# Will this change to a Trainium2 kernel pass its check?

The kernel runs 3 model parts in a row (bitnet, griffin, tinyllama) on the 8 cores of one Trainium2 chip. It is written with Tile and Bass and kept as a source tree under src/, which a build step joins into one file. The check builds it, runs it in the instruction-level simulator with the race detector on, and compares the outputs with a reference. The source before the change passes.

## The change

~~~diff
--- a/src/common/exchange.py
+++ b/src/common/exchange.py
@@ -1,18 +1,41 @@
 from contextlib import contextmanager
-from src.common.base import GROUP
+from concourse.replica_groups import get_cc_xor_peer_info
+from concourse import mybir
+from src.common.base import GROUP, RANKS
 GATHER = "R p c -> S p R c"
 GATHER_TOKENS = "R p t c -> S p t R c"
 GATHER_ROWS = "R p c -> S (R p) c"
 class Exchange:
-    def __init__(self, cc):
-        self.cc, self.used = cc, 0
+    def __init__(self, k, cc):
+        self.k, self.cc, self.used = k, cc, 0
+    def _next(self):
+        self.used += 1
+        return self.cc.sems[self.used - 1]
     def gather(self, dst, src, pattern=GATHER, **sizes):
-        sem = self.cc.sems[self.used]
-        self.used += 1
+        sem = self._next()
         inc = self.cc.remote_dma_broadcast_einops(dst, src, remote_sem=sem, repeat=pattern, sizes=sizes or None)
         self.cc.wait_inc(sem, inc, acquire=[dst])
+    def to_first(self, whole, pairs):
+        sem, pool = self._next(), [mybir.EngineType.Pool]
+        for arm in self.k.tc.SwitchCoreId(pool):
+            rank = arm.logical % RANKS
+            if rank:
+                to = get_cc_xor_peer_info(arm.logical, rank, node_id_4=arm.node_id_4)
+                for slot, source in pairs:
+                    self.cc.remote_dma(
+                        slot(rank),
+                        source,
+                        remote_sem=sem,
+                        pid=to.peer_pid,
+                        routing_id=to.peer_routing_id,
+                        dma_engine_mask=to.peer_dma_mask,
+                    )
+            else:
+                peers = (get_cc_xor_peer_info(arm.logical + r, r, node_id_4=arm.node_id_4) for r in range(1, RANKS))
+                engines = sum(bin(peer.peer_dma_mask).count("1") for peer in peers)
+                self.cc.wait_inc(sem, engines * len(pairs), acquire=[whole])
 @contextmanager
-def exchange(k, outs, gathers=None, stream=None):
-    with k.tc.collective(replica_groups=GROUP, shared_outs=[o[:] for o in outs], sems=gathers or len(outs), stream=stream) as cc:
-        yield Exchange(cc)
+def exchange(k, outs, gathers=None):
+    with k.tc.collective(replica_groups=GROUP, shared_outs=[o[:] for o in outs], sems=gathers or len(outs)) as cc:
+        yield Exchange(k, cc)
 
--- a/src/griffin/result.py
+++ b/src/griffin/result.py
@@ -1,5 +1,4 @@
 from src.common.base import P
-from src.common.exchange import GATHER_TOKENS
 from src.common.transpose import evacuate, transpose
 from src.griffin.config import OWN, TOKENS
 def turn_output(k, y):
@@ -11,7 +10,8 @@
         evacuate(k, mine[:n, t, :].rearrange("t (p i) -> t i p", i=2), ps[:n, 0:OWN].rearrange("t (i p) -> t i p", i=2))
     return mine
 def send(k, ex, out, mine):
-    ex.gather(out[:], mine[:], GATHER_TOKENS)
+    k.nc.vector.tensor_copy(out[:, :, 0, :], mine[:])
+    ex.to_first(out[:], [(lambda r, t=t: out[:, t, r, :], mine[:, t, :]) for t in range(2)])
 def store(k, every):
     for t, (t0, n) in enumerate(TOKENS):
         k.nc.sync.dma_start(out=k.outs[1][t0 : t0 + n, :], in_=every[:n, t, :, :].rearrange("p r c -> p (r c)"))
~~~

## Review

The change replaces the all-to-all gather in result.py by sends to the first core of each group, and drops the stream argument of exchange. Where in src are exchange, Exchange, stream, send and store used?

~~~text
$ grep -rnE 'exchange\(|Exchange|stream=|result|\.gather\(|SwitchCoreId|remote_dma|store\(|send\(' src
src/griffin/gates.py:52:        ex.gather(gathered[i][:], mine[:])
src/griffin/result.py:13:def send(k, ex, out, mine):
src/griffin/result.py:14:    ex.gather(out[:], mine[:], GATHER_TOKENS)
src/griffin/result.py:15:def store(k, every):
src/griffin/ffn.py:9:        handover.send(ex, i, x1[i][:], k.vectors("griffin_g_m", i), k.consts.ones[:])
src/griffin/ffn.py:35:        ex.gather(gathered[i][:], mine[:])
src/griffin/branches.py:30:        ex.gather(gathered[i][:], mine[:])
src/schedule.py:1:from src.bitnet import angles, attend, embed, ffn, qkv, result, weights, wo
src/schedule.py:16:from src.griffin import result as gresult
src/schedule.py:69:    with exchange(k, [raw]) as ex:
src/schedule.py:89:    with exchange(k, chunks) as ex:
src/schedule.py:94:    with exchange(k, handover.outs) as ex:
src/schedule.py:102:    with exchange(k, hidden, 5) as ex:
src/schedule.py:107:    with exchange(k, handover.outs) as ex:
src/schedule.py:110:                handover.send(ex, i, y[i][:, 0:256], k.vectors("griffin_g_a", i), k.consts.ones[:])
src/schedule.py:118:    x, out0 = [y0[i][:, 0:256] for i in range(2)], result.tiles(k)
src/schedule.py:120:    with exchange(k, [*gathered, out0[0]]) as ex:
src/schedule.py:123:        mine0 = result.turn_output(k, y0)
src/schedule.py:124:        result.send(ex, out0, *mine0, 0)
src/schedule.py:129:    with exchange(k, [*z, out0[0]]) as ex:
src/schedule.py:131:        result.send(ex, out0, *mine0, 1)
src/schedule.py:133:    with exchange(k, [*handover.outs, *out0], 5) as ex:
src/schedule.py:135:        result.send(ex, out0, *mine0, 2)
src/schedule.py:138:    with exchange(k, hidden) as ex:
src/schedule.py:142:    with exchange(k, [gathered]) as ex:
src/schedule.py:144:        tqkv.send(k, ex, gathered, y)
src/schedule.py:152:    out1 = gresult.turn_output(k, y1)
src/schedule.py:154:    result.store(k, *out0)
src/schedule.py:155:    with exchange(k, [mixed, every]) as ex:
src/schedule.py:156:        gresult.send(k, ex, every, out1)
src/schedule.py:161:    gresult.store(k, every)
src/common/handover.py:13:    def send(self, ex, i, view, gain, weight):
src/common/handover.py:20:        ex.gather(chunk, send[:])
src/common/handover.py:25:        ex.gather(self.rows[:], self.row[:], GATHER_ROWS)
src/common/exchange.py:6:class Exchange:
src/common/exchange.py:12:        inc = self.cc.remote_dma_broadcast_einops(dst, src, remote_sem=sem, repeat=pattern, sizes=sizes or None)
src/common/exchange.py:15:def exchange(k, outs, gathers=None, stream=None):
src/common/exchange.py:16:    with k.tc.collective(replica_groups=GROUP, shared_outs=[o[:] for o in outs], sems=gathers or len(outs), stream=stream) as cc:
src/common/exchange.py:17:        yield Exchange(cc)
src/tinyllama/attend.py:80:    ex.gather(gathered[:], mine[:], "R p h b -> S p R h b")
(54 lines in all)
~~~

No exchange call in src/schedule.py passes stream, so dropping that argument reaches none of those calls; gresult.send stands at line 156 inside exchange(k, [mixed, every]). What do the lines around it do before and after, and where are every and out1 allocated?

~~~text
$ cat -n src/schedule.py | sed -n '100,165p'
100	    hidden = [k.tile(f"b_hid{i}") for i in range(4)]
101	    ffn.clear_rests(k, hidden)
102	    with exchange(k, hidden, 5) as ex:
103	        rstd = Rstd(k, "b_n2", handover.rows, BITNET_D, power=1)
104	        ffn.up(k, ex, hidden, handover.chunks, rstd, w["b_wg"], w["b_wu"], rest)
105	    w.window(4, hidden[2][:, 0, :])
106	    handover = HandOver(k, ("g_x_mine", "g_sq", "g_x", "g_row", "g_rows"), 2)
107	    with exchange(k, handover.outs) as ex:
108	        def done(i, y):
109	            if i < 2:
110	                handover.send(ex, i, y[i][:, 0:256], k.vectors("griffin_g_a", i), k.consts.ones[:])
111	            if i == 1:
112	                handover.send_squares(ex)
113	        y = ffn.down(k, hidden, w["b_wd"], x1, done)
114	    w.window(5, handover.rows)
115	    return y, handover
116	def griffin_layer(k, y0, handover):
117	    w = k.stream
118	    x, out0 = [y0[i][:, 0:256] for i in range(2)], result.tiles(k)
119	    gathered = [k.tile(f"g_u{i}") for i in range(2)]
120	    with exchange(k, [*gathered, out0[0]]) as ex:
121	        rstd = Rstd(k, "g_n1", handover.rows, GRIFFIN_D)
122	        own_u, side = branches.branches(k, ex, gathered, handover.chunks, rstd, w["g_wu"], w["g_wy"])
123	        mine0 = result.turn_output(k, y0)
124	        result.send(ex, out0, *mine0, 0)
125	    w.window(6, gathered[1][:, 0, :])
126	    k.blocks = cache.query_blocks(k)
127	    gates.load_table(k, 0, AF.Exp)
128	    z = [k.tile(f"g_z{i}") for i in range(2)]
129	    with exchange(k, [*z, out0[0]]) as ex:
130	        gates.recurrence(k, ex, z, gathered, w["g_wr"], w["g_wi"], own_u, side, k.prepared)
131	        result.send(ex, out0, *mine0, 1)
132	    handover = HandOver(k, ("g_x1_mine", "g_sq1_", "g_x1g", "g_row1", "g_rows1"), 2)
133	    with exchange(k, [*handover.outs, *out0], 5) as ex:
134	        x1 = gffn.output_projection(k, ex, handover, z, w["g_wo"], x)
135	        result.send(ex, out0, *mine0, 2)
136	    w.window(7, handover.rows)
137	    hidden = [k.tile(f"g_hid{i}") for i in range(4)]
138	    with exchange(k, hidden) as ex:
139	        rstd = Rstd(k, "g_n2", handover.rows, GRIFFIN_D)
140	        gffn.up(k, ex, hidden, handover.chunks, rstd, w["g_wg"], w["g_wup"])
141	    gathered = k.tile("t_x")
142	    with exchange(k, [gathered]) as ex:
143	        y = gffn.down(k, hidden, w["g_wd"], x1, lambda i, y: None)
144	        tqkv.send(k, ex, gathered, y)
145	    w.window(8, gathered[:, 0, 0, :])
146	    kT = cache.turn_keys(k, cache.arrange(k, w["t_kp_raw"], "t_kp"))
147	    return y, kT, gathered, out0
148	def tinyllama_layer(k, y1, gathered, kT, out0):
149	    w = k.stream
150	    mixed, every = k.tile("t_mix"), k.tile("g_y_all")
151	    x = two.own_input(k, y1)
152	    out1 = gresult.turn_output(k, y1)
153	    half = tqkv.take_half(k, gathered)
154	    result.store(k, *out0)
155	    with exchange(k, [mixed, every]) as ex:
156	        gresult.send(k, ex, every, out1)
157	        ps = tqkv.project(k, half, w["t_wq"], w["t_wk"], w["t_wv"])
158	        qk, v = tqkv.scale_rows(k, *ps, tqkv.rstd(k, half))
159	        roped = tqkv.rotate(k, qk, k.tiny_tables)
160	        tattend.attend(k, ex, mixed, roped, v, k.blocks, kT, w)
161	    gresult.store(k, every)
162	    two.output_projection(k, mixed, w["t_wo"], x)
163	def run(tc, ins, outs):
164	    plan = [*consts.PLAN, *landed_plan(LANDED), *vectors.plan(15), *BITNET, *GRIFFIN, *TINYLLAMA]
165	    with tc.sbuf_pool(name="sbuf", bufs=1) as sbuf, tc.psum_pool(name="psum", bufs=8) as psum:
~~~

Line 156 of src/schedule.py sends out1 into every inside the exchange that also holds mixed, and line 161 stores every. What shapes, loops and engines do the lines of src/griffin/result.py use for out, mine and the store?

~~~text
$ cat -n src/griffin/result.py | sed -n '1,20p'
1	from src.common.base import P
2	from src.common.exchange import GATHER_TOKENS
3	from src.common.transpose import evacuate, transpose
4	from src.griffin.config import OWN, TOKENS
5	def turn_output(k, y):
6	    mine = k.tile("g_y_mine")
7	    for t, (t0, n) in enumerate(TOKENS):
8	        ps = k.arena.half("y")
9	        for i in range(2):
10	            transpose(k, ps[:n, i * P : (i + 1) * P], y[:, i, t0 : t0 + n])
11	        evacuate(k, mine[:n, t, :].rearrange("t (p i) -> t i p", i=2), ps[:n, 0:OWN].rearrange("t (i p) -> t i p", i=2))
12	    return mine
13	def send(k, ex, out, mine):
14	    ex.gather(out[:], mine[:], GATHER_TOKENS)
15	def store(k, every):
16	    for t, (t0, n) in enumerate(TOKENS):
17	        k.nc.sync.dma_start(out=k.outs[1][t0 : t0 + n, :], in_=every[:n, t, :, :].rearrange("p r c -> p (r c)"))
~~~

Which files in lib/concourse define collective, remote_dma, wait_inc, SwitchCoreId and get_cc_xor_peer_info, which the new to_first relies on?

~~~text
$ grep -rnE 'def (collective|remote_dma|wait_inc|SwitchCoreId|get_cc_xor_peer_info|remote_dma_broadcast_einops|remote_dma_broadcast)\b|class .*Collective' lib/concourse
(library or docs, not printed)
~~~

Line 14 of src/griffin/result.py calls the gather, and lines 16 to 17 store every on each core that runs them. The grep showed wait_inc in lib/concourse/tile.py at 727. What does wait_inc's text say of what depends on the wait?

~~~text
$ cat -n lib/concourse/tile.py | sed -n '683,762p'
(library or docs, not printed)
~~~

Line 11 of src/griffin/result.py writes mine[:n, t, :] and the new line copies mine whole. Where in src do TOKENS, RANKS, GROUP, OWN and the tiles g_y_mine, g_y_all and t_mix stand?

~~~text
$ grep -rnE 'TOKENS\b|RANKS\b|GROUP\b|OWN =|g_y_mine|g_y_all|t_mix' src
src/griffin/config.py:4:OWN = 256
src/griffin/config.py:6:TOKENS = token_tiles(T)
src/griffin/result.py:2:from src.common.exchange import GATHER_TOKENS
src/griffin/result.py:4:from src.griffin.config import OWN, TOKENS
src/griffin/result.py:6:    mine = k.tile("g_y_mine")
src/griffin/result.py:7:    for t, (t0, n) in enumerate(TOKENS):
src/griffin/result.py:14:    ex.gather(out[:], mine[:], GATHER_TOKENS)
src/griffin/result.py:16:    for t, (t0, n) in enumerate(TOKENS):
src/griffin/plan.py:45:    ("g_y_mine", [P, 2, OWN], BF, 11, 12),
src/griffin/plan.py:46:    ("g_y_all", [P, 2, 8, OWN], BF, 11, 13),
src/schedule.py:150:    mixed, every = k.tile("t_mix"), k.tile("g_y_all")
src/common/base.py:8:RANKS = 8
src/common/base.py:9:GROUP = [list(range(RANKS))]
src/common/exchange.py:2:from src.common.base import GROUP
src/common/exchange.py:4:GATHER_TOKENS = "R p t c -> S p t R c"
src/common/exchange.py:16:    with k.tc.collective(replica_groups=GROUP, shared_outs=[o[:] for o in outs], sems=gathers or len(outs), stream=stream) as cc:
src/tinyllama/config.py:10:OWN = 256
src/tinyllama/plan.py:33:    ("t_mix_mine", [P, 4, MINE], BF, 12, 12),
src/tinyllama/plan.py:34:    ("t_mix", [P, 8, 4, MINE], BF, 11, 13),
src/tinyllama/plan.py:35:    ("t_mix_both", [P, 4, 4, 2, MINE], BF, 13, 13),
src/tinyllama/attend.py:63:    out = k.tile("t_mix_mine")
src/tinyllama/wo.py:13:    ps, y, both = k.arena.bank("two"), k.tile("t_y"), k.tile("t_mix_both")
src/bitnet/angles.py:1:from src.bitnet.config import HALF, SCALE, T, TOKENS
src/bitnet/angles.py:18:        for t, (t0, n) in enumerate(TOKENS):
src/bitnet/config.py:9:TOKENS = token_tiles(T)
src/bitnet/config.py:10:HALF_TOKENS = token_tiles(HALF)
src/bitnet/config.py:11:OWN = 384
src/bitnet/result.py:1:from src.bitnet.config import HALF_TOKENS, TOKENS, TWO
src/bitnet/result.py:3:from src.common.exchange import GATHER, GATHER_TOKENS
src/bitnet/result.py:9:    for t, (t0, n) in enumerate(TOKENS):
src/bitnet/result.py:14:    for t, (t0, n) in enumerate(HALF_TOKENS):
src/bitnet/result.py:24:        ex.gather(outs[1][:], half[:], GATHER_TOKENS)
src/bitnet/result.py:27:    for t, (t0, n) in enumerate(TOKENS):
src/bitnet/result.py:30:    for t, (t0, n) in enumerate(HALF_TOKENS):
src/bitnet/embed.py:1:from src.bitnet.config import D, HALF, HALF_TOKENS, SHARED, T, TILES, TOKENS, TWO
src/bitnet/embed.py:8:    for tile, (t0, n) in zip(tiles, TOKENS):
src/bitnet/embed.py:19:    pairs = [(shared[:n, t, :], x[k.rank.at(half + t0, n), k.rank.shared(P, SHARED)]) for t, (t0, n) in enumerate(HALF_TOKENS)]
src/bitnet/embed.py:28:    for t, (t0, n) in enumerate(TOKENS):
src/bitnet/embed.py:38:    n, junk, total = TOKENS[t][1], k.tile(f"b_junk{t}"), k.sums
src/bitnet/embed.py:57:        for t, (t0, n) in enumerate(HALF_TOKENS if i == 2 else TOKENS):
(47 lines in all)
~~~

RANKS is 8. What are T and token_tiles, which set whether line 11 of src/griffin/result.py fills all partitions of g_y_mine?

~~~text
$ grep -rnE '^T =|^T,|, T =|^P =|def token_tiles|import .*\bT\b|min\(P|MINE =|memset|memzero' src
src/griffin/gates.py:3:from src.griffin.config import OWN_COLUMNS, T, chunk_sources
src/griffin/config.py:2:T = 256
src/griffin/plan.py:4:from src.griffin.config import OWN, OWN_HIDDEN, T
src/griffin/ffn.py:3:from src.griffin.config import HIDDEN_COLUMNS, OWN_COLUMNS, T, chunk_sources
src/griffin/branches.py:3:from src.griffin.config import OWN_COLUMNS, T, chunk_sources
src/griffin/branches.py:18:        nc.gpsimd.memset(t[:, 0:3], 0.0)
src/common/base.py:7:P = 128
src/common/base.py:11:def token_tiles(count: int) -> list[tuple[int, int]]:
src/common/base.py:12:    return [(t, min(P, count - t)) for t in range(0, count, P)]
src/common/consts.py:21:            nc.gpsimd.memset(tile[:], 1.0)
src/common/consts.py:23:        nc.gpsimd.memset(self.causal[:], 0.0)
src/common/consts.py:25:        nc.vector.memset(self.ones[:], 1.0)
src/common/consts.py:26:        nc.vector.memset(self.halves[:], 0.5)
src/common/consts.py:27:        nc.vector.memset(self.ones8[:], 1.0)
src/common/consts.py:28:        nc.vector.memset(self.ones32[:], 1.0)
src/common/consts.py:29:        nc.vector.memset(self.sign[0:64, :], -1.0)
src/common/consts.py:30:        nc.vector.memset(self.sign[64:128, :], 1.0)
src/common/consts.py:31:        nc.vector.memset(self.powers[:, 0, :], -0.5)
src/common/consts.py:32:        nc.vector.memset(self.powers[:, 1, :], -1.5)
src/tinyllama/angles.py:12:    nc.vector.memset(ones[:], 1.0)
src/tinyllama/config.py:2:MINE = 24
src/tinyllama/cache.py:24:    k.nc.gpsimd.memset(out[:], 0.0)
src/bitnet/angles.py:1:from src.bitnet.config import HALF, SCALE, T, TOKENS
src/bitnet/config.py:2:T = 320
src/bitnet/result.py:7:    k.nc.gpsimd.memset(mine[64:128, 2, :], 0.0)
src/bitnet/result.py:8:    k.nc.gpsimd.memset(half[:, 1, :], 0.0)
src/bitnet/plan.py:1:from src.bitnet.config import HALF, OWN, OWN_HIDDEN, REST_ROWS, T, TILES
src/bitnet/weights.py:33:            k.nc.gpsimd.memset(tile[32:REST_AT], 0.0)
src/bitnet/ffn.py:1:from src.bitnet.config import OWN_HIDDEN, REST, REST_AT, REST_ROWS, T, hidden_chunks, model_chunks
src/bitnet/ffn.py:10:        k.nc.gpsimd.memset(tile[:, :, REST:REST_AT], 0.0)
src/bitnet/ffn.py:15:    k.nc.vector.memset(gathered[3][32:REST_AT], 0.0)
src/bitnet/embed.py:1:from src.bitnet.config import D, HALF, HALF_TOKENS, SHARED, T, TILES, TOKENS, TWO
src/bitnet/attend.py:1:from src.bitnet.config import HALF, HALF_TOKENS, T, TOKENS
src/bitnet/attend.py:8:    k.nc.gpsimd.memset(mask[:], 0.0)
src/bitnet/attend.py:29:    k.nc.gpsimd.memset(stat[:, 1, :], 1.0)
src/bitnet/wo.py:1:from src.bitnet.config import HALF, T, TWO, model_chunks
src/bitnet/qkv.py:1:from src.bitnet.config import KV_SHARE, T, TILES, TOKENS
src/bitnet/qkv.py:17:    k.nc.gpsimd.memset(mine[64:128, 2, :], 0.0)
~~~

T is 256 in src/griffin/config.py, so token_tiles gives two full tiles of 128 and line 11 fills g_y_mine. The send lines show that ranks other than 0 receive no slots of g_y_all, while lines 16 to 17 of src/griffin/result.py store all eight slots. Does src place any core switch, rank condition or output flag around the stores to outs?

~~~text
$ grep -rnE 'outs\[|k\.outs|self\.outs|uninit|partition_id|arena\.(half|bank)\("(y|two)|rank\b' src
src/griffin/result.py:8:        ps = k.arena.half("y")
src/griffin/result.py:17:        k.nc.sync.dma_start(out=k.outs[1][t0 : t0 + n, :], in_=every[:n, t, :, :].rearrange("p r c -> p (r c)"))
src/schedule.py:45:    return vectors.Vectors(k, sources, ("bitnet_g_m3", row_of(ins["bitnet_g_m"][k.rank.shared(128, 2048)])))
src/schedule.py:52:    k.rank = Rank(k.nc.sync)
src/common/kernel.py:4:        self.pid = engine.partition_id()
src/common/kernel.py:17:        self.tc, self.nc, self.ins, self.outs, self.arena = tc, tc.nc, ins, outs, arena
src/tinyllama/wo.py:13:    ps, y, both = k.arena.bank("two"), k.tile("t_y"), k.tile("t_mix_both")
src/tinyllama/wo.py:26:    nc.sync.dma_start(out=k.outs[2][:, :], in_=every[:].rearrange("p r c -> p (r c)"))
src/bitnet/result.py:10:        ps = k.arena.half("y")
src/bitnet/result.py:15:        ps = k.arena.half("y")
src/bitnet/result.py:22:    ex.gather(outs[0][:, t], mine[:, t], GATHER)
src/bitnet/result.py:24:        ex.gather(outs[1][:], half[:], GATHER_TOKENS)
src/bitnet/result.py:26:    out, issue = k.outs[0], k.nc.sync.dma_start
src/bitnet/weights.py:10:    return [(0, w[:, k.rank.own(TWO)]), (TWO, w[:, k.rank.shared(P, SHARED)])]
src/bitnet/embed.py:15:    columns = k.rank.own(TWO)
src/bitnet/embed.py:18:    half = k.rank.half * HALF
src/bitnet/embed.py:19:    pairs = [(shared[:n, t, :], x[k.rank.at(half + t0, n), k.rank.shared(P, SHARED)]) for t, (t0, n) in enumerate(HALF_TOKENS)]
src/bitnet/attend.py:12:    out, rank = k.tile("b_mask_half"), k.rank_dve
src/bitnet/attend.py:14:        k.nc.vector.tensor_copy(out[:, t, :], mask[:, rank.at(rank.other * HALF + P * (1 - t), T)])
~~~

The output stores run with no rank condition in the printed grep lines of src. Does lib/concourse hold a check of reads from bytes that another tensor wrote or nobody wrote?

~~~text
$ grep -rnE '[Uu]ninitiali[sz]ed|UninitRead|stale (read|data|bytes)|reads? .*never (been )?written|another tensor|no longer holds|unwritten' lib/concourse
(library or docs, not printed)
~~~

The grep pointed to lib/concourse/bass_interp_rust.pyi at lines 453 to 465, where a switch for checking uninitialised reads is on by default. Which reads does it cover, and what does it raise on?

~~~text
$ cat -n lib/concourse/bass_interp_rust.pyi | sed -n '440,475p'
(library or docs, not printed)
~~~

The earlier grep pointed to get_cc_xor_peer_info in lib/concourse/replica_groups.py at 551. Does peer_dma_mask describe the sender as the count in the rank 0 arm assumes?

~~~text
$ cat -n lib/concourse/replica_groups.py | sed -n '540,619p'
(library or docs, not printed)
~~~

The masks of to_first match: both arms give get_cc_xor_peer_info the sender and its xor to rank 0. Lines 461 to 463 of the interpreter stub say that, with this check on (the default), reading an unwritten or foreign byte raises. The earlier grep pointed to line 1131 of lib/concourse/bass_interp_rust.pyi for the core simulator's own check switch. Is it on by default?

~~~text
$ cat -n lib/concourse/bass_interp_rust.pyi | sed -n '1112,1170p'
(library or docs, not printed)
~~~

The stub's line 1131 gives the read check on by default. Hazards weighed: unsent slots, arrival count, overwrite of slot 0. How does the changed kernel come out?

## Verdict

1. The gather of g_y_all becomes a local tensor_copy into slot 0 plus sends from ranks 1 to 7 to rank 0 (RANKS is 8).
2. Before, the broadcast filled all eight slots on each core, and wait_inc acquired out ahead of the store at src/schedule.py line 161.
3. Now rank 0 gets slot r from rank r. Ranks 1 to 7 have only slot 0 written by the copy, and no send targets them.
4. Count: the rank 0 arm asks get_cc_xor_peer_info the same sender and xor as the sending arm, so the masks agree; two sends per peer match len(pairs). Per wait_inc's text, what depends on the wait after the join is held to the biggest total of any arm, and the join raises the rest to it. How much one send adds was not read.
5. Slot 0: the sends to rank 0 use r from 1 up, so they do not overlap the copy. T is 256, so g_y_mine is full.
6. Heaviest risk: src/griffin/result.py lines 15 to 17 store all slots of g_y_all with no rank condition. On ranks 1 to 7 slots 1 to 7 get no write through g_y_all. The interpreter stub says such a read raises, with the check on by default; whether the check run turns it off was not read. Likely outcome: bad read.

Forecast: bad read.

## The check

~~~text
tile_stack_bitnet_griffin_tinyllama.py: 40 modules, 1579 lines
E   concourse.bass_interp.WorkerFailure: Worker process crashed during simulation: 2 (exit code 1), 3 (exit code 1), 4 (exit code 1), 5 (exit code 1), 6 (exit code 1), 7 (exit code 1), 8 (exit code 1)
E   Worker 2 raised RuntimeError: Attempt to read data for sbuf tensor g_y_all_2177 (id: 312) accessed memory that's potentially conflicting with
E     - t_kp_raw_0_1766 (debug: Some(OpDebugInfo(OpDebugInfoData { op_name: None, tensorizer_id: None, filename: Some("tile_stack_bitnet_griffin_tinyllama.py"), lineno: Some(263), bass_funcname: Some("common_arena__Arena.tile"), kernel_name: Some("test_tile_stack_bitnet_griffin_tinyllama:timed_kernel"), 
E    [len(self.mem_ids) = 336]
E   caused by RuntimeError: in instruction I-3430: OpDebugInfo(OpDebugInfoData { op_name: None, tensorizer_id: None, filename: Some("tile_stack_bitnet_griffin_tinyllama.py"), lineno: Some(1162), bass_funcname: Some("griffin_result__store"), kernel_name: Some("test_tile_stack_bitnet_griffin_tinyllama:timed_kernel"), 
E   (The other workers' errors are in this exception's `raised`, and on stderr.)
1 failed
~~~

## Finding the cause

The check answered bad read: workers 2 to 8, cores 1 to 7, raised, worker 2's printed error naming g_y_all on bytes of t_kp_raw_0 in griffin_result__store. What does check.log say of the test, the outputs compared and the cores they are taken from?

~~~text
$ grep -rnE 'test_|assert_close|expected|output|timed_kernel\(|run_kernel|outs|core_ids|shard' check.log
18:RuntimeError: in instruction I-3430: OpDebugInfo(OpDebugInfoData { op_name: None, tensorizer_id: None, filename: Some("tile_stack_bitnet_griffin_tinyllama.py"), lineno: Some(1162), bass_funcname: Some("griffin_result__store"), kernel_name: Some("test_tile_stack_bitnet_griffin_tinyl
38:RuntimeError: in instruction I-3430: OpDebugInfo(OpDebugInfoData { op_name: None, tensorizer_id: None, filename: Some("tile_stack_bitnet_griffin_tinyllama.py"), lineno: Some(1162), bass_funcname: Some("griffin_result__store"), kernel_name: Some("test_tile_stack_bitnet_griffin_tinyl
58:RuntimeError: in instruction I-3430: OpDebugInfo(OpDebugInfoData { op_name: None, tensorizer_id: None, filename: Some("tile_stack_bitnet_griffin_tinyllama.py"), lineno: Some(1162), bass_funcname: Some("griffin_result__store"), kernel_name: Some("test_tile_stack_bitnet_griffin_tinyl
78:RuntimeError: in instruction I-3430: OpDebugInfo(OpDebugInfoData { op_name: None, tensorizer_id: None, filename: Some("tile_stack_bitnet_griffin_tinyllama.py"), lineno: Some(1162), bass_funcname: Some("griffin_result__store"), kernel_name: Some("test_tile_stack_bitnet_griffin_tinyl
98:RuntimeError: in instruction I-3430: OpDebugInfo(OpDebugInfoData { op_name: None, tensorizer_id: None, filename: Some("tile_stack_bitnet_griffin_tinyllama.py"), lineno: Some(1162), bass_funcname: Some("griffin_result__store"), kernel_name: Some("test_tile_stack_bitnet_griffin_tinyl
118:RuntimeError: in instruction I-3430: OpDebugInfo(OpDebugInfoData { op_name: None, tensorizer_id: None, filename: Some("tile_stack_bitnet_griffin_tinyllama.py"), lineno: Some(1162), bass_funcname: Some("griffin_result__store"), kernel_name: Some("test_tile_stack_bitnet_griffin_tiny
138:RuntimeError: in instruction I-3430: OpDebugInfo(OpDebugInfoData { op_name: None, tensorizer_id: None, filename: Some("tile_stack_bitnet_griffin_tinyllama.py"), lineno: Some(1162), bass_funcname: Some("griffin_result__store"), kernel_name: Some("test_tile_stack_bitnet_griffin_tiny
172:E     - t_kp_raw_0_1766 (debug: Some(OpDebugInfo(OpDebugInfoData { op_name: None, tensorizer_id: None, filename: Some("tile_stack_bitnet_griffin_tinyllama.py"), lineno: Some(263), bass_funcname: Some("common_arena__Arena.tile"), kernel_name: Some("test_tile_stack_bitnet_griffin_ti
174:E   caused by RuntimeError: in instruction I-3430: OpDebugInfo(OpDebugInfoData { op_name: None, tensorizer_id: None, filename: Some("tile_stack_bitnet_griffin_tinyllama.py"), lineno: Some(1162), bass_funcname: Some("griffin_result__store"), kernel_name: Some("test_tile_stack_bitne
~~~

The check printed the failing instruction in griffin_result__store. How does src/bitnet/result.py store its own outputs, and does it place any core condition on them?

~~~text
$ cat -n src/bitnet/result.py | sed -n '1,45p'
1	from src.bitnet.config import HALF_TOKENS, TOKENS, TWO
2	from src.common.base import P
3	from src.common.exchange import GATHER, GATHER_TOKENS
4	from src.common.transpose import evacuate, transpose
5	def turn_output(k, y):
6	    mine, half = k.tile("b_y_mine"), k.tile("b_y_half")
7	    k.nc.gpsimd.memset(mine[64:128, 2, :], 0.0)
8	    k.nc.gpsimd.memset(half[:, 1, :], 0.0)
9	    for t, (t0, n) in enumerate(TOKENS):
10	        ps = k.arena.half("y")
11	        for i in range(2):
12	            transpose(k, ps[:n, i * P : (i + 1) * P], y[i][:, t0 : t0 + n])
13	        evacuate(k, mine[:n, t, :].rearrange("t (p i) -> t i p", i=2), ps[:n, 0:TWO].rearrange("t (i p) -> t i p", i=2))
14	    for t, (t0, n) in enumerate(HALF_TOKENS):
15	        ps = k.arena.half("y")
16	        transpose(k, ps[:n, 0:P], y[2][:, t0 : t0 + n])
17	        evacuate(k, half[:n, t, :], ps[:n, 0:P])
18	    return mine, half
19	def tiles(k):
20	    return k.tile("b_y_all"), k.tile("b_y_shared")
21	def send(ex, outs, mine, half, t):
22	    ex.gather(outs[0][:, t], mine[:, t], GATHER)
23	    if t == 2:
24	        ex.gather(outs[1][:], half[:], GATHER_TOKENS)
25	def store(k, every, shared):
26	    out, issue = k.outs[0], k.nc.sync.dma_start
27	    for t, (t0, n) in enumerate(TOKENS):
28	        issue(out=out[t0 : t0 + n, 0:2048], in_=every[:n, t, :, :].rearrange("p r c -> p (r c)"))
29	    halves = out.rearrange("(b t) c -> b t c", b=2)[:, :, 2048:2560].rearrange("b t (a c) -> b t a c", a=4)
30	    for t, (t0, n) in enumerate(HALF_TOKENS):
31	        source = shared[:n, t, :, :].rearrange("p (a b) c -> p b a c", b=2)
32	        for b in range(2):
33	            issue(out=halves[b, t0 : t0 + n], in_=source[:, b])
~~~

The check printed that seven workers crashed in the store of g_y_all. Do sources in lib/concourse/kernels show other uses of SwitchCoreId?

~~~text
$ grep -rnE 'SwitchCoreId\(|switch_core_id\(' lib/concourse/kernels
(library or docs, not printed)
~~~

Which lines of lib/concourse speak of an output shard, of rank 0 outputs or of a timed_kernel wrapper?

~~~text
$ grep -rnE 'timed_kernel|output_shard|out_shard|first core'"'"'?s? (output|result)|outputs? (of|from) (core 0|rank 0|the first)|results\[0\]' lib/concourse
(library or docs, not printed)
~~~

The check.log grep did not show which cores' outputs count; src/bitnet/result.py stores without a condition; the lib search named a mismatch check at bass2jax.py 3770. What do check.log lines 156 to 202 show of the test's comparison?

~~~text
$ cat -n check.log | sed -n '156,202p'
170	E   concourse.bass_interp.WorkerFailure: Worker process crashed during simulation: 2 (exit code 1), 3 (exit code 1), 4 (exit code 1), 5 (exit code 1), 6 (exit code 1), 7 (exit code 1), 8 (exit code 1)
171	E   Worker 2 raised RuntimeError: Attempt to read data for sbuf tensor g_y_all_2177 (id: 312) accessed memory that's potentially conflicting with
172	E     - t_kp_raw_0_1766 (debug: Some(OpDebugInfo(OpDebugInfoData { op_name: None, tensorizer_id: None, filename: Some("tile_stack_bitnet_griffin_tinyllama.py"), lineno: Some(263), bass_funcname: Some("common_arena__Arena.tile"), kernel_name: Some("test_tile_stack_bitnet_griffin_tinyllama:timed_kernel"), ant_traceback: Some("  File \"test_sim_stack_bitnet_griffin_tinyllama.py\", line 1161, in test_tile_stack_bitnet_griffin_tinyllama\n    _rtest()\n  File \"test_sim_stack_bitnet_griffin_tinyllama.py\", line 867, in test_tile_stack_bitnet_griffin_tinyllama\n    _ret = tile_stack_bitnet_griffin_tinyllama_kernel(tc, ins, outs)\n  File \"src/main.py:17, in tile_stack_bitnet_griffin_tinyllama_kernel\n    schedule__run(tc, ins, outs)\n  File \"src/schedule.py:170, in schedule__run\n    y1
173	E    [len(self.mem_ids) = 336]
174	E   caused by RuntimeError: in instruction I-3430: OpDebugInfo(OpDebugInfoData { op_name: None, tensorizer_id: None, filename: Some("tile_stack_bitnet_griffin_tinyllama.py"), lineno: Some(1162), bass_funcname: Some("griffin_result__store"), kernel_name: Some("test_tile_stack_bitnet_griffin_tinyllama:timed_kernel"), ant_traceback: Some("  File \"test_sim_stack_bitnet_griffin_tinyllama.py\", line 1161, in test_tile_stack_bitnet_griffin_tinyllama\n    _rtest()\n  File \"test_sim_stack_bitnet_griffin_tinyllama.py\", line 867, in test_tile_stack_bitnet_griffin_tinyllama\n    _ret = tile_stack_bitnet_griffin_tinyllama_kernel(tc, ins, outs)\n  File \"src/main.py:17, in tile_stack_bitnet_griffin_tinyllama_kernel\n    schedule__run(tc, ins, outs)\n  File \"src/schedule.py:171, in schedule_
175	E   (The other workers' errors are in this exception's `raised`, and on stderr.)
177	WARNING  concourse:_compat.py:1116 tile_critical section (traced at src/common/stream.py:24) still waits and drains, because done= leaves out t_v_new_3240
178	INFO     concourse:_compat.py:1108   [tile-sched] seeded slot tags at schedule_block entry: 332
179	INFO     concourse:_compat.py:1108 coresim phase load the stock activation tables: 0.55s wall, 0.54s cpu in this process
[cut]
~~~

The lib search named _mismatched_output_shards in lib/concourse/bass2jax.py at 3770. Does it compare the replicated outputs of the cores, which would refuse a store on one core?

~~~text
$ cat -n lib/concourse/bass2jax.py | sed -n '3768,3820p'
(library or docs, not printed)
~~~

The check showed the store as the reader. SwitchCoreId takes a list of engines; which engine name does subchip_allgather.py carry for the sync queue?

~~~text
$ grep -rnE 'EngineType\.(SP|Sync)\b' lib/concourse/kernels/custom_comms/subchip_allgather.py
(nothing)
~~~

The grep of subchip_allgather.py gave no engine name, and the mismatch check in bass2jax.py belongs to a determinism test. check.log shows no comparison, so which cores count stays open. How is the sync engine named in mybir for SwitchCoreId's list?

~~~text
$ grep -rnE 'EngineType\.(SP|Sync)\b' lib/concourse/bass.py
(library or docs, not printed)
~~~

Line 1447 of lib/concourse/bass.py makes an engine of type mybir.EngineType.SP, likely the sync engine. The SwitchCoreId call in to_first names its engine in the same form, mybir.EngineType.Pool. The cores whose outputs are compared were not shown. Does restricting the griffin store to rank 0 cure the read on ranks 1 to 7?

Worker 2, core 1, raised in griffin_result__store: reading g_y_all found bytes last written by t_kp_raw_0; workers 3 to 8 also crashed, while worker 1, core 0, is not in that list. The change replaced the broadcast of src/griffin/result.py line 14 by a local copy into slot 0 and ex.to_first, which sends only to rank 0. On ranks 1 to 7 the copy fills slot 0 of g_y_all and no send fills slots 1 to 7. The store in src/griffin/result.py, called at src/schedule.py line 161 with no rank condition, still reads all eight slots on each core. So on ranks 1 to 7 it reads bytes left by the earlier tile. The line that set it off is the dma_start in store.

~~~diff
--- a/src/griffin/result.py
+++ b/src/griffin/result.py
@@ -1,4 +1,5 @@
-from src.common.base import P
+from concourse import mybir
+from src.common.base import P, RANKS
 from src.common.transpose import evacuate, transpose
 from src.griffin.config import OWN, TOKENS
 def turn_output(k, y):
@@ -13,6 +14,8 @@
     k.nc.vector.tensor_copy(out[:, :, 0, :], mine[:])
     ex.to_first(out[:], [(lambda r, t=t: out[:, t, r, :], mine[:, t, :]) for t in range(2)])
 def store(k, every):
-    for t, (t0, n) in enumerate(TOKENS):
-        k.nc.sync.dma_start(out=k.outs[1][t0 : t0 + n, :], in_=every[:n, t, :, :].rearrange("p r c -> p (r c)"))
+    for arm in k.tc.SwitchCoreId([mybir.EngineType.SP]):
+        if arm.logical % RANKS == 0:
+            for t, (t0, n) in enumerate(TOKENS):
+                k.nc.sync.dma_start(out=k.outs[1][t0 : t0 + n, :], in_=every[:n, t, :, :].rearrange("p r c -> p (r c)"))
 
~~~

The read error likely goes away, as ranks 1 to 7 no longer read g_y_all. The check passes if it compares the griffin output of rank 0; if it compares that output on each core, it likely reports wrong or NaN values on ranks 1 to 7.

~~~text
tile_stack_bitnet_griffin_tinyllama.py: 40 modules, 1582 lines
Relative error of output 0 in the simulator: 5.557e-03
Relative error of output 1 in the simulator: 7.025e-03
Relative error of output 2 in the simulator: 7.030e-03
1 passed
~~~

The fix was run again with one part left out at a time (lines of the changed kernel):
- src/griffin/result.py:1: needed; without it: E   NameError: name 'mybir' is not defined
- src/griffin/result.py:16: needed; without it: E   concourse.bass_interp.WorkerFailure: Worker process crashed during simulation: 2 (exit code 1), 3 (exit code 1), 4 (exit code 1), 5 (exit code 1), 6 (exit code 1), 7 (exit code 1), 8 (exit code 1)

## Why

In src/griffin/result.py the change replaced the gather into g_y_all by a local copy into slot 0 and sends from ranks 1 to 7 to rank 0. On ranks 1 to 7 nothing then filled slots 1 to 7, yet store still read all eight. Workers 2 to 8 crashed; worker 2's error, raised in griffin_result__store, named g_y_all on bytes of t_kp_raw_0. The message does not name the slot; that follows from the source. With the store limited to rank 0 the check passed, and with that part of the patch left out the same seven workers crashed. To carry away: the store of g_y_all held where every core that ran it had all eight slots filled, by the gather or by the copy and the sends, and failed where cores with slot 0 alone filled ran it.

Read before the verdict: src/schedule.py:100-165, src/griffin/result.py:1-20, lib/concourse/tile.py:683-762, lib/concourse/bass_interp_rust.pyi:440-475, lib/concourse/replica_groups.py:540-619, lib/concourse/bass_interp_rust.pyi:1112-1170.
